# Will this change to a Trainium2 kernel pass its check?

The kernel runs 3 model parts in a row (tinystar, lstm, stablelm) on the 8 cores of one Trainium2 chip. It is written with Tile and Bass and kept as a source tree under src/, which a build step joins into one file. The check builds it, runs it in the instruction-level simulator with the race detector on, and compares the outputs with a reference. The source before the change passes.

## The change

~~~diff
--- a/src/common/order.py
+++ b/src/common/order.py
@@ -28,6 +28,7 @@
 class Section:
     def __init__(self, lanes, name):
         self.lanes, self.name, self.keys, self.credits, self.arrivals = lanes, name, {}, {}, {}
+        self.ends, self.hands = {}, []
         self.pe, self.act, self.dve, self.pool, self.sp = lanes.pe, lanes.act, lanes.dve, lanes.pool, lanes.sp
     def _all(self):
         return [self.pe, self.act, self.dve, self.pool, self.sp, *self.lanes.dmas]
@@ -37,8 +38,10 @@
         self.guard = self.lanes.tc.tile_critical(name=self.name, done=self.keys)
         self.guard.__enter__()
         return self
-    def done(self, lane, *tensors, at=None):
-        self.keys.setdefault((lane.sem, lane.n if at is None else at), []).extend(t[:] for t in tensors)
+    def done(self, lane, *tensors):
+        self.ends.setdefault(lane, {}).update((t.name, t) for t in tensors)
+    def hand(self, lane, *tensors, skip=0):
+        self.hands.append((lane, lane.n + skip, tensors))
     def give(self, what, lane, n=None):
         self.credits.setdefault(what, []).append((lane, lane.n if n is None else n))
     def claim(self, lane, *what):
@@ -55,8 +58,10 @@
         return n
     def __exit__(self, *args):
         if args[0] is None:
+            for lane, n, tensors in self.hands:
+                self.keys.setdefault((lane.sem, min(n, lane.n)), []).extend(t[:] for t in tensors)
             for lane in self._all():
                 if lane.n:
-                    self.keys.setdefault((lane.sem, lane.n), [])
+                    self.keys.setdefault((lane.sem, lane.n), []).extend(t[:] for t in self.ends.get(lane, {}).values())
         return self.guard.__exit__(*args)
 
--- a/src/common/stream.py
+++ b/src/common/stream.py
@@ -9,7 +9,7 @@
     def __init__(self, tensors):
         self.tensors, self.put, self.got = tensors, 0, 0
     def free(self, s, *tensors):
-        s.done(s.pe, *tensors)
+        s.hand(s.pe, *tensors)
         for t in tensors:
             s.give(t.name, s.pe)
     def load(self, view):
@@ -37,7 +37,7 @@
             s.claim(s.sp, *load.names)
             for out, in_ in load.copies:
                 s.load(lane, out, in_)
-            s.done(lane, load.tensor)
+            s.hand(lane, load.tensor)
             s.arrivals.setdefault(load.tensor.name, []).append((lane, lane.n))
             self.sent += 1
 
--- a/src/lstm/cell.py
+++ b/src/lstm/cell.py
@@ -23,7 +23,8 @@
                              skip_group_check=True)
         last = nc.tensor.matmul(out, lhsT=p.b_in[:, q * P:(q + 1) * P], rhs=c.ones[:, 0:len(steps) * SEQS], start=False, stop=False,
                                 skip_group_check=True)
-    s.done(s.pe, p.w_in, p.b_in, p.xs[i], c.ones, arena.pairs[i % 2], at=s.pe.mark(last))
+    s.pe.mark(last)
+    s.done(s.pe, p.w_in, p.b_in, p.xs[i], c.ones, arena.pairs[i % 2])
 def back(s, arena, p, i, t, state):
     nc, gates = s.lanes.nc, gates_of(arena, i)
     for q in (IN, FORGET, OUT, CELL):
@@ -33,8 +34,8 @@
                                     stop=k == KT - 1, skip_group_check=True)
             if q == IN and k == 0:
                 first = s.pe.mark(last)
-    s.done(s.pe, p.w_back, arena.pairs[i % 2], at=s.pe.mark(last))
-    return first, s.pe.n
+    s.done(s.pe, p.w_back, arena.pairs[i % 2])
+    return first, s.pe.mark(last)
 def advance(s, arena, p, i, t, ready):
     nc, gates = s.lanes.nc, gates_of(arena, i)
     view = gates.rearrange("p (q n) -> p q n", n=PITCH)[:, :, t * SEQS:(t + 1) * SEQS]
@@ -43,6 +44,7 @@
     sig = s.act.mark(nc.scalar.activation(p.gate[:, 0:3, :], view[:, 0:3, :], Act.Sigmoid))
     tan = s.act.mark(nc.scalar.activation(p.gate[:, CELL, :], view[:, CELL, :], Act.Tanh))
     s.give(("gates", i % 2), s.act, tan)
+    s.hand(s.act, arena.pairs[i % 2])
     s.dve.wait(s.act, sig)
     s.dve.mark(nc.vector.tensor_tensor(p.prod[:, 1, :], p.gate[:, FORGET, :], old[:], Alu.mult))
     s.dve.wait(s.act, tan)
@@ -52,8 +54,8 @@
     s.act.wait(s.dve, n)
     n = s.act.mark(nc.scalar.activation(p.prod[:, 0, :], new[:], Act.Tanh))
     s.dve.wait(s.act, n)
-    s.done(s.act, p.prod, new)
+    s.hand(s.act, p.gate, p.prod, new)
     s.dve.mark(nc.vector.tensor_tensor(p.send[t][:], p.gate[:, OUT, :], p.prod[:, 0, :], Alu.mult))
-    s.done(s.dve, p.gate, p.prod, p.send[t], *p.cell)
-    s.done(s.act, p.gate, arena.pairs[i % 2])
+    s.hand(s.dve, p.send[t])
+    s.hand(s.dve, p.gate, p.prod, *p.cell, skip=1)
 
--- a/src/lstm/plan.py
+++ b/src/lstm/plan.py
@@ -21,8 +21,9 @@
         self.w_own = const.take("ls_w_own", [P, KT, P], BF16)
         self.b_in = const.take("ls_b_in", [1, 4 * P], BF16)
         self.b_own = const.take("ls_b_own", [P, 1], F32)
-        self.w_in = arena.region("ring").take("ls_w_in", [P, KT, 4 * P], BF16)
-        self.w_back = arena.region("ring", skip=9 * 1024).take("ls_w_back", [P, KT, 4 * P], BF16)
+        raw = arena.region("raw")
+        self.w_in = raw.take("ls_w_in", [P, KT, 4 * P], BF16)
+        self.w_back = raw.take("ls_w_back", [P, KT, 4 * P], BF16)
         self.h0 = [arena.region("ring", skip=(8 + 9 * i) * 1024).take(f"ls_h0{i}", [SEQS, HID // 2], BF16) for i in range(2)]
         late = arena.region("ring", skip=62 * 1024)
         self.c0 = late.take("ls_c0", [SEQS, P], BF16)
--- a/src/lstm/project.py
+++ b/src/lstm/project.py
@@ -23,7 +23,8 @@
     s.give(bank, s.act, s.act.mark(nc.scalar.copy(p.y1[i][:].rearrange("p t u -> p (t u)"), ps)))
     s.done(s.pe, p.w_own, p.state[i], p.yt, c.ident, arena.pairs[bank // 2])
     s.done(s.dve, p.yt, p.b_own, p.xown, arena.pairs[bank // 2])
-    s.done(s.act, p.y1[i], arena.pairs[bank // 2])
+    s.hand(s.act, p.y1[i])
+    s.done(s.act, arena.pairs[bank // 2])
 def first_rows(s, arena, c, p, bank):
     nc = s.lanes.nc
     ps = arena.bank16(bank)[:, 0:P]
@@ -32,5 +33,5 @@
     s.dve.wait(s.pe, n)
     s.give(bank, s.dve, s.dve.mark(nc.vector.tensor_copy(p.first[:], ps)))
     s.done(s.pe, p.yt)
-    s.done(s.dve, p.first)
+    s.hand(s.dve, p.first)
 
--- a/src/schedule.py
+++ b/src/schedule.py
@@ -23,9 +23,9 @@
     w_q, w_k, w_v, w_o = stablelm_load.weights(ins, sl)
     slots = ts.slots.tensors
     w_back, w_in, h0a, h0b, c0, *rest = lstm_load.loads(ins, c, ls)
-    start = [w_v.over(slots[6]), w_in.over(slots[0]), w_back.over(slots[1]), h0a.over(slots[0]), h0b.over(slots[1]), c0.over(slots[6]), *rest]
+    start = [*rest, c0.over(slots[6]), w_v.over(slots[6]), h0a.over(slots[0]), w_q.over(slots[0]), h0b.over(slots[1]), w_k.over(slots[1])]
     wkv, w_q1, w_o1 = second[:3]
-    return [*first, *keys[0], *keys[1], wkv, w_q1, w_o1, *second[3:9], w_q, w_k, *keys[2], *keys[3], *second[9:], *keys[4], *start,
+    return [*first, *keys[0], *keys[1], wkv, w_q1, w_o1, *second[3:9], w_back, w_in, *keys[2], *keys[3], *second[9:], *keys[4], *start,
             *(half for pair in keys[5:] for half in pair), *values, w_o]
 def run(tc, ins, outs):
     nc = tc.nc
--- a/src/stablelm/attend.py
+++ b/src/stablelm/attend.py
@@ -120,5 +120,6 @@
         s.dve.wait(s.pe, n)
         s.dve.mark(nc.vector.tensor_copy(p.mixt[half][:].rearrange("p u b -> p (u b)"), out))
         s.done(s.pe, p.m1, p.stack, p.mixb, self.c.ident, *self.arena.pairs[0:2])
-        s.done(s.dve, p.mix32, p.mixb, p.mixt[half], p.stat, p.qkv, *self.arena.pairs[0:2])
+        s.hand(s.dve, p.mixt[half])
+        s.done(s.dve, p.mix32, p.mixb, p.stat, p.qkv, *self.arena.pairs[0:2])
 
--- a/src/stablelm/plan.py
+++ b/src/stablelm/plan.py
@@ -1,7 +1,7 @@
 from src.common.types import BF16, F32, P
 from src.stablelm.config import BATCH, CHUNK, GROUPS, HALF, HEADS, KT, OWN, PER, ROT, RUN
 KB = 1024
-VALUES = (("ring", 18 * KB), ("ring", 27 * KB), ("ring", 36 * KB), ("ring", 45 * KB), ("raw", 0), ("raw", 8 * KB), ("ring", 54 * KB), ("ring", 0))
+VALUES = (("ring", 18 * KB), ("ring", 27 * KB), ("ring", 36 * KB), ("ring", 45 * KB), ("raw", 0), ("ring", 0), ("ring", 54 * KB), ("raw", 8 * KB))
 class Plan:
     def __init__(self, arena):
         const = arena.region("const", skip=14 * KB + 512)
@@ -13,9 +13,7 @@
         self.stack = const.take("sl_stack", [P, OWN // HEADS], BF16)
         self.place = const.take("sl_place", [P, PER], F32)
         self.quarter = const.take("sl_quarter", [P, GROUPS], F32)
-        raw = arena.region("raw")
-        self.w = [raw.take(f"sl_w{n}", [P, KT, OWN], BF16) for n in "qk"]
-        self.w.append(arena.region("ring", skip=54 * KB).take("sl_wv", [P, KT, OWN], BF16))
+        self.w = [arena.region("ring", skip=skip * KB).take(f"sl_w{n}", [P, KT, OWN], BF16) for n, skip in (("q", 0), ("k", 9), ("v", 54))]
         self.w_o = arena.region("ring", skip=9 * KB).take("sl_w_o", [P, KT, OWN], BF16)
         keys = arena.region("keys")
         self.keys = [keys.take(f"sl_k{i}", [P, CHUNK, RUN], BF16) for i in range(BATCH // CHUNK)]
--- a/src/tinystar/project.py
+++ b/src/tinystar/project.py
@@ -26,7 +26,8 @@
     n = chain(s, out, lambda k: p.wkv[l][:, k, :], p, tiles)
     s.dve.wait(s.pe, n)
     s.dve.mark(s.lanes.nc.vector.tensor_scalar(p.kv[:], out, p.vec[l][:, B_KV:B_KV + 1], None, Alu.add))
-    s.done(s.dve, p.kv, arena.pairs[0])
+    s.hand(s.dve, p.kv)
+    s.done(s.dve, arena.pairs[0])
     s.done(s.pe, p.wkv[l], arena.pairs[0])
 def queries(s, arena, p, l, w, tiles):
     nc = s.lanes.nc
~~~

## Review

src/common/order.py is the file where done, hand and the exit of a Section change. How do lanes, marks, waits and keys work there?

~~~text
$ cat -n src/common/order.py | sed -n '1,75p'
1	class Lane:
2	    def __init__(self, engine, sem):
3	        self.engine, self.sem, self.n, self.seen = engine, sem, 0, {}
4	    def mark(self, inst, by=1):
5	        inst.then_inc(self.sem, by)
6	        self.n += by
7	        return self.n
8	    def wait(self, other, n):
9	        if n > self.seen.get(other, 0):
10	            self.engine.wait_ge(other.sem, n)
11	            self.seen[other] = n
12	    def wait_self(self):
13	        self.wait(self, self.n)
14	class Lanes:
15	    def __init__(self, tc):
16	        nc = tc.nc
17	        self.tc, self.nc = tc, nc
18	        self.pe = Lane(nc.tensor, tc.alloc_semaphore("lane_pe"))
19	        self.act = Lane(nc.scalar, tc.alloc_semaphore("lane_act"))
20	        self.dve = Lane(nc.vector, tc.alloc_semaphore("lane_dve"))
21	        self.pool = Lane(nc.gpsimd, tc.alloc_semaphore("lane_pool"))
22	        self.sp = Lane(nc.sync, None)
23	        self.dmas = []
24	    def dma(self, name):
25	        lane = Lane(None, self.tc.alloc_semaphore(name))
26	        self.dmas.append(lane)
27	        return lane
28	class Section:
29	    def __init__(self, lanes, name):
30	        self.lanes, self.name, self.keys, self.credits, self.arrivals = lanes, name, {}, {}, {}
31	        self.pe, self.act, self.dve, self.pool, self.sp = lanes.pe, lanes.act, lanes.dve, lanes.pool, lanes.sp
32	    def _all(self):
33	        return [self.pe, self.act, self.dve, self.pool, self.sp, *self.lanes.dmas]
34	    def __enter__(self):
35	        for lane in self._all():
36	            lane.n, lane.seen = 0, {}
37	        self.guard = self.lanes.tc.tile_critical(name=self.name, done=self.keys)
38	        self.guard.__enter__()
39	        return self
40	    def done(self, lane, *tensors, at=None):
41	        self.keys.setdefault((lane.sem, lane.n if at is None else at), []).extend(t[:] for t in tensors)
42	    def give(self, what, lane, n=None):
43	        self.credits.setdefault(what, []).append((lane, lane.n if n is None else n))
44	    def claim(self, lane, *what):
45	        for one in what:
46	            for other, n in self.credits.pop(one, ()):
47	                lane.wait(other, n)
48	    def arrived(self, lane, tensor):
49	        for dma, n in self.arrivals.get(tensor.name, ()):
50	            lane.wait(dma, n)
51	    def load(self, lane, out, in_, *tensors, engine=None):
52	        n = lane.mark((engine or self.lanes.nc.sync).dma_start(out=out, in_=in_), 16)
53	        if tensors:
54	            self.done(lane, *tensors)
55	        return n
56	    def __exit__(self, *args):
57	        if args[0] is None:
58	            for lane in self._all():
59	                if lane.n:
60	                    self.keys.setdefault((lane.sem, lane.n), [])
61	        return self.guard.__exit__(*args)
~~~

order.py lines 34-61 showed that a Section zeroes each lane, and that done keys tensors by semaphore and count for tile_critical. The change makes done mean the lane's final count. Which lines in src/ call done, free, Section or tile_critical?

~~~text
$ grep -rnE '\.done\(|\.free\(|Section\(|tile_critical|\.sent|at=' src
src/duet.py:64:        with Section(lanes, "wait") as s:
src/duet.py:70:        with Section(lanes, "last_rows") as s:
src/duet.py:71:            self.stream.pump(s, len(self.stream.loads) - self.stream.sent)
src/duet.py:77:        with Section(lanes, "decode") as s:
src/tinystar/start.py:28:    s.done(s.dve, gap, p.mask, p.maskt, c.core)
src/tinystar/start.py:29:    s.done(s.act, p.maskt, arena.pairs[3])
src/tinystar/start.py:30:    s.done(s.pe, arena.pairs[3])
src/tinystar/start.py:37:    with Section(lanes, "start") as s:
src/tinystar/start.py:46:        s.done(s.dve, p.xn, *p.x)
src/tinystar/start.py:48:        s.done(s.pe, arena.pairs[2], c.ident)
src/tinystar/start.py:49:        s.done(s.dve, arena.pairs[2])
src/tinystar/start.py:52:    with Section(lanes, "masks") as s:
src/tinystar/start.py:55:        s.done(s.pe, p.mask, c.ident)
src/tinystar/start.py:57:    with Section(lanes, "vectors") as s:
src/tinystar/start.py:59:        s.done(s.pe, arena.pairs[2], c.ident)
src/tinystar/start.py:60:        s.done(s.dve, arena.pairs[2])
src/tinystar/project.py:29:    s.done(s.dve, p.kv, arena.pairs[0])
src/tinystar/project.py:30:    s.done(s.pe, p.wkv[l], arena.pairs[0])
src/tinystar/project.py:46:            s.done(lane, arena.pairs[1 + n // 2])
src/tinystar/project.py:47:    p.slots.free(s, w)
src/tinystar/project.py:48:    s.done(s.pe, p.ht, *arena.pairs[1:])
src/tinystar/project.py:49:    s.done(s.dve, p.qt, p.vec[l])
src/tinystar/project.py:50:    s.done(s.act, p.qt, p.vec[l])
src/tinystar/project.py:53:    with Section(lanes, f"project{l}") as s:
src/tinystar/project.py:57:        s.done(s.dve, p.mv, p.xn, *p.x)
src/tinystar/project.py:59:        s.done(s.pe, p.xn, c.ident)
src/tinystar/project.py:61:        s.done(s.dve, p.ht, p.rstd)
src/tinystar/project.py:62:        s.done(s.act, p.ht)
src/tinystar/ffn.py:36:                p.slots.free(s, weights[t // 6])
src/tinystar/ffn.py:46:    with Section(lanes, f"out{l}") as s:
src/tinystar/ffn.py:49:        p.slots.free(s, w_o)
src/tinystar/ffn.py:52:        s.done(s.pe, p.mix, p.rows[l], c.ones, pairs[1])
src/tinystar/ffn.py:53:        s.done(s.dve, pairs[1], *p.x)
src/tinystar/ffn.py:55:    with Section(lanes, f"ffn{l}") as s:
src/tinystar/ffn.py:59:        s.done(s.dve, p.mv, p.xn)
src/tinystar/ffn.py:62:        s.done(s.pe, p.ht, p.xn, pairs[0], pairs[2], pairs[3])
src/tinystar/ffn.py:63:        s.done(s.act, p.ht, p.hid, p.vec[l], pairs[0], pairs[2], pairs[3])
src/tinystar/ffn.py:67:        p.slots.free(s, *downs)
src/tinystar/ffn.py:68:        s.done(s.pe, p.hid, p.rows[l], pairs[1], c.ident, c.ones)
src/tinystar/ffn.py:70:        s.done(s.dve, p.ht, p.vec[l], pairs[1], pairs[3], *p.x)
(123 lines in all)
~~~

The change reorders the load list of src/schedule.py. What are first, keys, second, values and the run function there?

~~~text
$ cat -n src/schedule.py | sed -n '1,50p'
1	from src.common.arena import Arena
2	from src.common.consts import Consts
3	from src.common.exchange import Exchange
4	from src.common.order import Lanes, Section
5	from src.common.stream import Stream
6	from src.duet import Duet
7	from src.outputs import PARTS, Outputs
8	from src.lstm import load as lstm_load
9	from src.lstm.config import STEPS
10	from src.lstm.plan import Plan as LstmPlan
11	from src.stablelm import load as stablelm_load
12	from src.stablelm.keys import Keys
13	from src.stablelm.plan import Plan as StablelmPlan
14	from src.tinystar import layers as tinystar
15	from src.tinystar import load as tinystar_load
16	from src.tinystar.plan import Plan as TinystarPlan
17	SENDS = 2 + STEPS + STEPS + 1 + PARTS + STEPS // 2 + 2 + 1
18	def all_loads(ins, c, ts, ls, sl):
19	    first, second = tinystar_load.loads(ins, ts, 0), tinystar_load.loads(ins, ts, 1)
20	    halves = stablelm_load.cache(sl.keys, ins["stablelm_k_past"], 2)
21	    keys = [halves[i:i + 2] for i in range(0, len(halves), 2)]
22	    values = stablelm_load.cache(sl.values, ins["stablelm_v_past"], 2)
23	    w_q, w_k, w_v, w_o = stablelm_load.weights(ins, sl)
24	    slots = ts.slots.tensors
25	    w_back, w_in, h0a, h0b, c0, *rest = lstm_load.loads(ins, c, ls)
26	    start = [w_v.over(slots[6]), w_in.over(slots[0]), w_back.over(slots[1]), h0a.over(slots[0]), h0b.over(slots[1]), c0.over(slots[6]), *rest]
27	    wkv, w_q1, w_o1 = second[:3]
28	    return [*first, *keys[0], *keys[1], wkv, w_q1, w_o1, *second[3:9], w_q, w_k, *keys[2], *keys[3], *second[9:], *keys[4], *start,
29	            *(half for pair in keys[5:] for half in pair), *values, w_o]
30	def run(tc, ins, outs):
31	    nc = tc.nc
32	    arena, lanes = Arena(nc), Lanes(tc)
33	    ts, ls, sl = TinystarPlan(arena), LstmPlan(arena), StablelmPlan(arena)
34	    outputs = Outputs(nc, outs)
35	    c = Consts(lanes, arena)
36	    stream = Stream(lanes)
37	    stream.add(all_loads(ins, c, ts, ls, sl))
38	    keys = Keys(lanes, arena, c, sl)
39	    buffers = [*(t[:] for t in (*ts.kvall, *ls.xt, *ls.state, sl.x, *sl.mixall, sl.y2all)), *outputs.buffers()]
40	    vectors = lanes.dma("sl_vectors")
41	    with Exchange(tc, SENDS, buffers) as exchange:
42	        def between():
43	            with Section(lanes, "sl_small") as s:
44	                stablelm_load.small(s, ins, sl, vectors)
45	        def before_last():
46	            with Section(lanes, "sl_columns") as s:
47	                stablelm_load.columns(s, arena, c, sl, 4)
48	        tinystar.run(lanes, arena, c, ts, stream, exchange, ins, between, before_last, keys)
49	        Duet(lanes, arena, c, ls, sl, keys, stream, exchange).run(ts.x, outputs)
50	    nc.sync.dma_start(out=outs[2][:, :], in_=sl.y2all[:].rearrange("b r n -> b (r n)"))
~~~

The change replaces done with hand in free and pump of src/common/stream.py. How do slots, over, names and pump work?

~~~text
$ cat -n src/common/stream.py | sed -n '1,42p'
1	RING = 10
2	class Load:
3	    def __init__(self, tensor, *copies):
4	        self.tensor, self.copies, self.names = tensor, copies, [tensor.name]
5	    def over(self, *tensors):
6	        self.names += [t.name for t in tensors]
7	        return self
8	class Slots:
9	    def __init__(self, tensors):
10	        self.tensors, self.put, self.got = tensors, 0, 0
11	    def free(self, s, *tensors):
12	        s.done(s.pe, *tensors)
13	        for t in tensors:
14	            s.give(t.name, s.pe)
15	    def load(self, view):
16	        self.put += 1
17	        t = self.tensors[(self.put - 1) % len(self.tensors)]
18	        return Load(t, (t[:], view))
19	    def halves(self, low, high):
20	        load = self.load(low)
21	        half = load.tensor.shape[0] // 2
22	        return Load(load.tensor, (load.tensor[0:half], low), (load.tensor[half:], high))
23	    def take(self):
24	        self.got += 1
25	        return self.tensors[(self.got - 1) % len(self.tensors)]
26	class Stream:
27	    def __init__(self, lanes):
28	        self.lanes = lanes
29	        self.rings = [lanes.dma(f"ring{i}") for i in range(RING)]
30	        self.loads, self.sent = [], 0
31	    def add(self, loads):
32	        self.loads += loads
33	    def pump(self, s, n=1):
34	        for load in self.loads[self.sent:self.sent + n]:
35	            lane = self.rings[self.sent % RING]
36	            s.sp.wait(lane, lane.n)
37	            s.claim(s.sp, *load.names)
38	            for out, in_ in load.copies:
39	                s.load(lane, out, in_)
40	            s.done(lane, load.tensor)
41	            s.arrivals.setdefault(load.tensor.name, []).append((lane, lane.n))
42	            self.sent += 1
~~~

The change moves ls_w_in and ls_w_back to raw in src/lstm/plan.py. Which tensors lie in ring there?

~~~text
$ cat -n src/lstm/plan.py | sed -n '1,30p'
1	from src.common.types import BF16, F32, P
2	from src.lstm.config import FT, HID, KT, PER, SEQS, STEPS
3	class Plan:
4	    def __init__(self, arena):
5	        early = arena.region("act", skip=3072)
6	        self.xt = [early.take(f"ls_xt{n}", [P, 8, FT * PER], BF16) for n in range(STEPS)]
7	        act = arena.region("act", skip=12 * 1024)
8	        self.state = [act.take(f"ls_state{i}", [P, 2, KT, SEQS], BF16) for i in range(4)]
9	        self.h0t = act.take("ls_h0t", [P, KT, SEQS], BF16)
10	        self.xs = [act.take(f"ls_xs{i}", [P, 2, FT, SEQS], BF16) for i in range(4)]
11	        self.xown = act.take("ls_xown", [P, STEPS, SEQS], BF16)
12	        self.send = [act.take(f"ls_send{i}", [P, SEQS], BF16) for i in range(2)]
13	        self.cell = [act.take(f"ls_cell{i}", [P, SEQS], F32) for i in range(2)]
14	        self.gate = act.take("ls_gate", [P, 4, SEQS], F32)
15	        self.prod = act.take("ls_prod", [P, 2, SEQS], F32)
16	        self.xsend = act.take("ls_xsend", [P, STEPS, FT, PER], BF16)
17	        self.yt = act.take("ls_yt", [P, 2, SEQS], BF16)
18	        self.y1 = [act.take(f"ls_y1{i}", [SEQS, 2, P], BF16) for i in range(4)]
19	        self.y0 = arena.region("act", skip=46080).take("y0", [P, FT * P], BF16)
20	        const = arena.region("const", skip=11 * 1024)
21	        self.w_own = const.take("ls_w_own", [P, KT, P], BF16)
22	        self.b_in = const.take("ls_b_in", [1, 4 * P], BF16)
23	        self.b_own = const.take("ls_b_own", [P, 1], F32)
24	        self.w_in = arena.region("ring").take("ls_w_in", [P, KT, 4 * P], BF16)
25	        self.w_back = arena.region("ring", skip=9 * 1024).take("ls_w_back", [P, KT, 4 * P], BF16)
26	        self.h0 = [arena.region("ring", skip=(8 + 9 * i) * 1024).take(f"ls_h0{i}", [SEQS, HID // 2], BF16) for i in range(2)]
27	        late = arena.region("ring", skip=62 * 1024)
28	        self.c0 = late.take("ls_c0", [SEQS, P], BF16)
29	        self.b_row = late.take("ls_b_row", [1, P], BF16)
30	        self.first = late.take("ls_first", [P, P], BF16)
~~~

schedule.py line 16 imports the tinystar plan, and line 24 takes the slots from it. Who occupies the slots in the tinystar plan?

~~~text
$ cat -n src/tinystar/plan.py | sed -n '1,41p'
1	from src.common.stream import Slots
2	from src.common.types import BF16, F32, P
3	from src.tinystar.config import B_Q, D, E, FFN, GROUPS, JT, KT, LAYERS, VECTORS
4	class Plan:
5	    def __init__(self, arena):
6	        act = arena.region("act")
7	        self.x = [act.take(f"ts_x{h}", [P, D // 2], F32) for h in range(2)]
8	        self.kvall = [act.take("ts_kvall0", [P, 8, P], BF16)]
9	        self.wkv = [act.take("ts_wkv0", [P, KT, P], BF16)]
10	        act = arena.region("act", skip=12 * 1024)
11	        self.kvall.append(act.take("ts_kvall1", [P, 8, P], BF16))
12	        self.wkv.append(act.take("ts_wkv1", [P, KT, P], BF16))
13	        self.xn = act.take("ts_xn", [P, D], BF16)
14	        self.ht = act.take("ts_ht", [P, KT, P], BF16)
15	        self.qt = act.take("ts_qt", [P, GROUPS, 512], BF16)
16	        self.kt = act.take("ts_kt", [P, JT, P], BF16)
17	        self.kv = act.take("ts_kv", [P, P], BF16)
18	        self.vrow = act.take("ts_vrow", [P, JT, P], BF16)
19	        self.vt = act.take("ts_vt", [P, JT, E], BF16)
20	        self.st = act.take("ts_st", [P, 2, 6], F32)
21	        self.mv = act.take("ts_mv", [P, 2], F32)
22	        self.rstd = act.take("ts_rstd", [P, 1], F32)
23	        self.top = act.take("ts_top", [P, 12], BF16)
24	        self.pt = [act.take(f"ts_pt{i}", [P, 512], BF16) for i in range(4)]
25	        self.ones = act.take("ts_ones", [P, E], BF16)
26	        self.inv = act.take("ts_inv", [P, 4], F32)
27	        self.diag = act.take("ts_diag", [P, 4, P], BF16)
28	        self.wide = act.take("ts_wide", [E, 512], F32)
29	        self.mix = act.take("ts_mix", [P, KT, P], BF16)
30	        self.hid = act.take("ts_hid", [P, FFN // P, P], BF16)
31	        const = arena.region("const", skip=2048)
32	        self.mask = const.take("ts_mask", [P, 2 * P], BF16)
33	        late = arena.region("act", skip=43904)
34	        assert act.at <= late.at
35	        self.maskt = late.take("ts_maskt", [P, 2, 4, P], BF16)
36	        self.rows = [const.take(f"ts_rows{l}", [1, 2 * D], BF16) for l in range(LAYERS)]
37	        self.vrows = [const.take(f"ts_vrows{l}", [VECTORS - B_Q, P], BF16) for l in range(LAYERS)]
38	        self.vec16 = [const.take(f"ts_vec16{l}", [P, B_Q], BF16) for l in range(LAYERS)]
39	        self.vec = [const.take(f"ts_vec{l}", [P, VECTORS], F32) for l in range(LAYERS)]
40	        ring = arena.region("ring")
41	        self.slots = Slots([ring.take(f"ts_w{i}", [P, 6, D], BF16) for i in range(7)])
~~~

schedule.py lines 27-29 split second at indexes 3 and 9. The slots each load uses depend on the file src/tinystar/load.py. In what order are slots filled per layer?

~~~text
$ cat -n src/tinystar/load.py | sed -n '1,45p'
1	import concourse.bass as bass
2	from src.common.stream import Load
3	from src.common.types import P, Alu
4	from src.tinystar.config import B_A, B_KV, B_M, B_Q, B_UP, D, E, G_A, G_M, HEADS, KT, SCALE
5	def first(s, ins, c, p, lane):
6	    view = ins["tinystar_x"].rearrange("(i c) d -> i c d", c=8)[:, bass.ds(c.pid, 1), :]
7	    return s.load(lane, p.xn[:], view.rearrange("i c d -> i (c d)"), p.xn)
8	def key_value_weights(ins, p, l):
9	    view = lambda name: ins[name][l, :, :].rearrange("(p k) n -> p k n", k=KT)
10	    return Load(p.wkv[l], (p.wkv[l][:, :, 0:E], view("tinystar_w_k")), (p.wkv[l][:, :, E:P], view("tinystar_w_v")))
11	def vectors(s, ins, p, l, lane):
12	    load = lambda out, in_: s.load(lane, out, in_, engine=None if l else s.lanes.nc.scalar)
13	    for at, name in ((G_A, "g_a"), (B_A, "b_a"), (G_M, "g_m"), (B_M, "b_m")):
14	        load(p.vec16[l][:, at:at + KT], ins["tinystar_" + name][l, :].rearrange("(p k) -> p k", k=KT))
15	    load(p.vec16[l][:, B_UP:B_Q].rearrange("p (b k) -> p b k", k=KT), ins["tinystar_b_up"][l, :].rearrange("(b p k) -> p b k", p=P, k=KT))
16	    heads = ins["tinystar_b_q"][l, :].rearrange("(h e) -> h e", e=E)
17	    for h, name in enumerate(("b_k", "b_v")):
18	        cols = slice(h * E, (h + 1) * E)
19	        load(p.vrows[l][0:HEADS, cols], heads)
20	        load(p.vrows[l][HEADS:HEADS + 1, cols], ins["tinystar_" + name][l:l + 1, :])
21	    for h, name in enumerate(("b_o", "b_down")):
22	        load(p.rows[l][0:1, h * D:(h + 1) * D], ins["tinystar_" + name][l:l + 1, :])
23	    s.done(lane, p.vrows[l], p.rows[l], p.vec16[l])
24	def vector_columns(s, arena, c, p, l, bank, lane):
25	    nc = s.lanes.nc
26	    n = HEADS + 1
27	    ps = arena.bank16(bank)[:, 0:n]
28	    s.pe.wait(lane, lane.n)
29	    k = s.pe.mark(nc.tensor.transpose(ps, p.vrows[l][:], c.ident[0:n, 0:n]))
30	    s.done(s.pe, p.vrows[l])
31	    s.dve.wait(lane, lane.n)
32	    s.dve.mark(nc.vector.tensor_copy(p.vec[l][:, 0:B_Q], p.vec16[l][:]))
33	    s.dve.wait(s.pe, k)
34	    s.dve.mark(nc.vector.tensor_scalar(p.vec[l][:, B_Q:B_KV], ps[:, 0:HEADS], SCALE, None, Alu.mult))
35	    s.dve.mark(nc.vector.tensor_copy(p.vec[l][:, B_KV:B_KV + 1], ps[:, HEADS:n]))
36	    s.done(s.dve, p.vec[l], p.vec16[l])
37	def blocks(ins, p, l):
38	    view = lambda name: ins[name][l, :, :].rearrange("(p k) n -> p k n", k=KT)
39	    up = view("tinystar_w_up")
40	    down = ins["tinystar_w_down"][l, :, :].rearrange("(b p k) n -> b p k n", p=P, k=KT)
41	    w_o = ins["tinystar_w_o"][l, :, :].rearrange("(u k e) n -> u e k n", u=2, e=E)
42	    loads = [p.slots.load(view("tinystar_w_q")), p.slots.halves(w_o[0], w_o[1])]
43	    return loads + [p.slots.load(up[:, :, b * D:(b + 1) * D]) for b in range(4)] + [p.slots.load(down[b]) for b in range(4)]
44	def loads(ins, p, l):
45	    return [key_value_weights(ins, p, l), *blocks(ins, p, l)]
~~~

schedule.py line 25 unpacks the lstm loads as w_back, w_in, h0a, h0b, c0 and rest, and line 26 names over() slots for w_in, w_back, h0a, h0b and c0, not for rest. What does src/lstm/load.py load, and is there a fixed order?

~~~text
$ cat -n src/lstm/load.py | sed -n '1,18p'
1	import concourse.bass as bass
2	from src.common.stream import Load
3	from src.common.types import P
4	from src.lstm.config import GATES, HID
5	def gate_columns(pid, w, src):
6	    view = src.rearrange("(k p) (g c u) -> p g c k u", p=P, g=4, c=8)
7	    return Load(w, *((w[:, :, q * P:(q + 1) * P], view[:, g, bass.ds(pid, 1), :, :].rearrange("p c k u -> p (c k) u")) for q, g in enumerate(GATES)))
8	def own(pid, view):
9	    return view[:, bass.ds(pid, 1)]
10	def loads(ins, c, p):
11	    bias = ins["lstm_b_in"].rearrange("(o g c u) -> o g c u", o=1, g=4, c=8)
12	    b_in = Load(p.b_in, *((p.b_in[:, q * P:(q + 1) * P], bias[:, g, bass.ds(c.pid, 1), :].rearrange("o c u -> o (c u)")) for q, g in enumerate(GATES)))
13	    c0 = own(c.pid, ins["lstm_c0"].rearrange("b (c u) -> b c u", c=8)).rearrange("b c u -> b (c u)")
14	    b_row = own(c.pid, ins["lstm_b_o"].rearrange("(o c n) -> o c n", o=1, c=8)).rearrange("o c n -> o (c n)")
15	    w_own = own(c.pid, ins["lstm_w_o"].rearrange("(k p) (c u) -> p c k u", p=P, c=8)).rearrange("p c k u -> p (c k) u")
16	    h0 = [Load(t, (t[:], ins["lstm_h0"][:, i * HID // 2:(i + 1) * HID // 2])) for i, t in enumerate(p.h0)]
17	    return [gate_columns(c.pid, p.w_back, ins["lstm_w_back"]), gate_columns(c.pid, p.w_in, ins["lstm_w_in"]), *h0, Load(p.c0, (p.c0[:], c0)),
18	            Load(p.b_row, (p.b_row[:], b_row)), b_in, Load(p.w_own, (p.w_own[:], w_own))]
~~~

Hazards: (a) b_row lies at ring 62 KB inside slots[6] and now precedes the loads naming slots[6]; (b) w_q and w_k over slots with h0 tails; (c) skip=1 counts; (d) final-count keys. The grep of done and free listed src/tinystar/ffn.py. Which pumps and frees decide (a) in ffn.py?

~~~text
$ cat -n src/tinystar/ffn.py | sed -n '1,70p'
1	from src.common import norm
2	from src.common.order import Section
3	from src.common.types import P, Act, Alu
4	from src.tinystar.config import B_M, B_UP, D, EPS, FFN, G_M, HALF, KT
5	from src.tinystar.project import normed
6	UP_BANKS = (4, 5, 0, 1, 4, 5)
7	def residual(s, arena, c, p, l, lhs, weights, row, ready):
8	    nc, n = s.lanes.nc, 6 * len(weights)
9	    for h in range(2):
10	        cols, out = slice(h * HALF, (h + 1) * HALF), arena.bank(2 + h)[:, 0:HALF]
11	        for k in range(n):
12	            ready(k)
13	            s.arrived(s.pe, weights[k // 6])
14	            nc.tensor.matmul(out, lhsT=lhs[:, k, :], rhs=weights[k // 6][:, k % 6, cols], start=k == 0, stop=False)
15	        bias = p.rows[l][:, row + cols.start:row + cols.stop]
16	        m = s.pe.mark(nc.tensor.matmul(out, lhsT=c.ones[:, 0:P], rhs=bias, start=False, stop=True))
17	        s.dve.wait(s.pe, m)
18	        s.dve.mark(nc.vector.tensor_tensor(p.x[h][:], p.x[h][:], out, Alu.add))
19	        s.dve.wait_self()
20	        s.dve.mark(nc.vector.bn_stats(p.st[:, h, :], p.x[h][:]))
21	def up(s, arena, p, l, weights, tiles):
22	    nc, groups = s.lanes.nc, []
23	    for g, bank in enumerate(UP_BANKS):
24	        s.claim(s.pe, bank)
25	        if g >= 4:
26	            s.pe.wait(s.act, groups[g - 4])
27	        for i in range(4):
28	            t = 4 * g + i
29	            w = weights[t // 6][:, :, t % 6::6]
30	            for k in range(KT):
31	                s.pe.wait(*tiles[k])
32	                last = nc.tensor.matmul(arena.bank(bank)[:, i * P:(i + 1) * P], lhsT=w[:, k, :], rhs=p.ht[:, k, :], start=k == 0, stop=k == KT - 1)
33	            if i == 3 or t % 6 == 5:
34	                n = s.pe.mark(last)
35	            if t % 6 == 5:
36	                p.slots.free(s, weights[t // 6])
37	        s.act.wait(s.pe, n)
38	        for i in range(4):
39	            t = 4 * g + i
40	            n = s.act.mark(nc.scalar.activation(p.hid[:, t, :], arena.bank(bank)[:, i * P:(i + 1) * P], Act.Gelu_apprx_tanh,
41	                                                bias=p.vec[l][:, B_UP + t:B_UP + t + 1]))
42	        groups.append(n)
43	    return groups
44	def run(lanes, arena, c, p, l, cached, stream, loads):
45	    pairs = arena.pairs
46	    with Section(lanes, f"out{l}") as s:
47	        w_o = p.slots.take()
48	        residual(s, arena, c, p, l, p.mix, [w_o], 0, lambda k: None)
49	        p.slots.free(s, w_o)
50	        stream.pump(s, loads[0])
51	        norm.finish_stats(s, p, EPS)
52	        s.done(s.pe, p.mix, p.rows[l], c.ones, pairs[1])
53	        s.done(s.dve, pairs[1], *p.x)
54	    norm.power(lanes, c, p)
55	    with Section(lanes, f"ffn{l}") as s:
56	        if l:
57	            cached.turn(s, 3, (s.act,))
58	        tiles = normed(s, arena, c, p, l, G_M, B_M)
59	        s.done(s.dve, p.mv, p.xn)
60	        ups = [p.slots.take() for _ in range(4)]
61	        groups = up(s, arena, p, l, ups, tiles)
62	        s.done(s.pe, p.ht, p.xn, pairs[0], pairs[2], pairs[3])
63	        s.done(s.act, p.ht, p.hid, p.vec[l], pairs[0], pairs[2], pairs[3])
64	        stream.pump(s, loads[1])
65	        downs = [p.slots.take() for _ in range(4)]
66	        residual(s, arena, c, p, l, p.hid, downs, D, lambda k: s.pe.wait(s.act, groups[k // 4]))
67	        p.slots.free(s, *downs)
68	        s.done(s.pe, p.hid, p.rows[l], pairs[1], c.ident, c.ones)
69	        norm.finish_stats(s, p, EPS)
70	        s.done(s.dve, p.ht, p.vec[l], pairs[1], pairs[3], *p.x)
~~~

stream.py lines 33-42 showed that a load waits for credits of its own names alone. At which lines of src/ is pump called, and with what counts?

~~~text
$ grep -rnE 'pump\(|\.claim\(|\.arrived\(|turn\(' src
src/duet.py:10:    def turn(self, n):
src/duet.py:11:        return lambda s: self.keys.turn(s, n)
src/duet.py:12:    def pump(self, n):
src/duet.py:13:        return lambda s: self.stream.pump(s, n)
src/duet.py:43:            (self.pump(1), self.second_drive, self.own_inputs(0), self.by_step(2), self.by_step(3), self.drive(1, low), self.turn(1)),
src/duet.py:44:            (self.pump(1), self.own_inputs(1), self.drive(1, high), self.turn(3)),
src/duet.py:45:            (self.pump(1), self.project(0), self.first_rows, self.by_step(4), self.by_step(5), self.drive(2, low), self.turn(2)),
src/duet.py:46:            (self.pump(1), self.own_inputs(2), self.drive(2, high), self.statistics, self.by_step(6), self.by_step(7), self.turn(3)),
src/duet.py:47:            (self.pump(1), self.own_inputs(3), self.turned, self.drive(3, low), self.turn(2)),
src/duet.py:48:            (self.pump(1), self.drive(3, high), self.qkv(0)),
src/duet.py:49:            (self.pump(1), self.qkv(1), self.project(1), self.turn(1)),
src/duet.py:50:            (self.pump(1), self.qkv(2), self.project(2)),
src/duet.py:65:            self.keys.turn(s, 5)
src/duet.py:71:            self.stream.pump(s, len(self.stream.loads) - self.stream.sent)
src/duet.py:72:            self.keys.turn(s, 32 - self.keys.next)
src/tinystar/start.py:39:        stream.pump(s, 2)
src/tinystar/project.py:12:        n = norm.turn(s, c, 6 + h, ps, [p.xn[:, k::KT] for k in range(3 * h, 3 * h + 3)], ready)
src/tinystar/project.py:35:        s.claim(s.pe, 2 + n)
src/tinystar/project.py:55:            cached.turn(s, 3, (s.act,))
src/tinystar/ffn.py:13:            s.arrived(s.pe, weights[k // 6])
src/tinystar/ffn.py:24:        s.claim(s.pe, bank)
src/tinystar/ffn.py:50:        stream.pump(s, loads[0])
src/tinystar/ffn.py:57:            cached.turn(s, 3, (s.act,))
src/tinystar/ffn.py:64:        stream.pump(s, loads[1])
src/tinystar/attend.py:64:    def turn(self, g, j):
src/tinystar/attend.py:140:        stream.pump(s, loads)
src/tinystar/attend.py:150:                a.turn(g, j)
src/common/norm.py:17:def turn(s, c, bank, ps, tiles, ready):
src/common/norm.py:18:    s.claim(s.pe, bank)
src/common/stream.py:33:    def pump(self, s, n=1):
src/common/stream.py:37:            s.claim(s.sp, *load.names)
src/lstm/project.py:10:    s.claim(s.pe, bank)
src/lstm/project.py:30:    s.claim(s.pe, bank)
src/lstm/cell.py:18:    s.claim(s.pe, ("inputs", i), ("gates", i % 2))
src/stablelm/attend.py:73:        s.claim(s.pe, 4 + g)
src/stablelm/attend.py:79:            s.arrived(s.pe, values)
src/stablelm/heads.py:15:        n = norm.turn(s, c, 6 + h, ps, [p.xn[:, k * P:(k + 1) * P] for k in range(4 * h, 4 * h + 4)], ready[h])
src/stablelm/heads.py:26:    s.claim(s.pe, bank)
src/stablelm/heads.py:77:        s.claim(s.pe, 6 + u)
src/stablelm/heads.py:90:    s.claim(s.pe, 6)
(43 lines in all)
~~~

ffn.py lines 50 and 64 pump loads[0] and loads[1], whose values come from a caller; schedule.py line 14 imports src/tinystar/layers.py. How many loads does each layer's section send?

~~~text
$ cat -n src/tinystar/layers.py | sed -n '1,17p'
1	from src.tinystar import attend, ffn, project, start
2	from src.tinystar.config import E, LAYERS
3	def run(lanes, arena, c, p, stream, exchange, ins, between, before_last, keys):
4	    gap, vectors = start.run(lanes, arena, c, p, stream, ins)
5	    for l in range(LAYERS):
6	        project.run(lanes, arena, c, p, l, keys)
7	        exchange.gather(p.kvall[l][:], p.kv[:])
8	        if l == 0:
9	            start.later(lanes, arena, c, p, ins, gap, vectors)
10	        attend.run(lanes, arena, c, p, l, stream, (7, 12)[l])
11	        if l == 0:
12	            start.second_vectors(lanes, arena, c, p)
13	            lanes.nc.gpsimd.memset(p.qt[E:E + 1, :, :], 0.0)
14	            between()
15	        else:
16	            before_last()
17	        ffn.run(lanes, arena, c, p, l, keys, stream, ((1, 8), (1, 12))[l])
~~~

layers.py lines 10-17 gave pumps 7, 12, (1, 8) and (1, 12): down3, keys4, then b_row go out in ffn1 while slots[6], the second up block, may still be read. For the race hazard, do other lines of src/ make SP wait, or use slots[6] or b_row outside those already read?

~~~text
$ grep -rnE 'sp\.wait|b_row|slots\[|slots\.(take|load|halves|free)' src
src/duet.py:23:            s.sp.wait(s.dve, s.dve.n)
src/tinystar/project.py:47:    p.slots.free(s, w)
src/tinystar/project.py:60:        queries(s, arena, p, l, p.slots.take(), tiles)
src/tinystar/ffn.py:36:                p.slots.free(s, weights[t // 6])
src/tinystar/ffn.py:47:        w_o = p.slots.take()
src/tinystar/ffn.py:49:        p.slots.free(s, w_o)
src/tinystar/ffn.py:60:        ups = [p.slots.take() for _ in range(4)]
src/tinystar/ffn.py:65:        downs = [p.slots.take() for _ in range(4)]
src/tinystar/ffn.py:67:        p.slots.free(s, *downs)
src/tinystar/attend.py:139:        s.sp.wait(s.pe, a.scored[0])
src/tinystar/load.py:42:    loads = [p.slots.load(view("tinystar_w_q")), p.slots.halves(w_o[0], w_o[1])]
src/tinystar/load.py:43:    return loads + [p.slots.load(up[:, :, b * D:(b + 1) * D]) for b in range(4)] + [p.slots.load(down[b]) for b in range(4)]
src/schedule.py:26:    start = [w_v.over(slots[6]), w_in.over(slots[0]), w_back.over(slots[1]), h0a.over(slots[0]), h0b.over(slots[1]), c0.over(slots[6]), *rest]
src/common/stream.py:36:            s.sp.wait(lane, lane.n)
src/common/consts.py:20:            s.sp.wait(s.pool, n)
src/lstm/start.py:42:        n = s.pe.mark(nc.tensor.transpose(ps[:, SEQS:SEQS + 1], p.b_row[:], c.ident[0:1, 0:1]))
src/lstm/start.py:47:        s.done(s.pe, *p.h0, p.c0, p.b_row, c.ident, arena.pairs[2])
src/lstm/plan.py:29:        self.b_row = late.take("ls_b_row", [1, P], BF16)
src/lstm/steps.py:19:        s.sp.wait(s.pe, first)
src/lstm/load.py:14:    b_row = own(c.pid, ins["lstm_b_o"].rearrange("(o c n) -> o c n", o=1, c=8)).rearrange("o c n -> o (c n)")
src/lstm/load.py:18:            Load(p.b_row, (p.b_row[:], b_row)), b_in, Load(p.w_own, (p.w_own[:], w_own))]
~~~

The grep showed the direct sp.wait calls in src/, and b_row's load without any over() of its own; SP also waits through claim (stream.py line 37, order.py lines 44-47). Hazard (a) should therefore fire in ffn1, while the remaining hazards are weighed below it.

## Verdict

1. The change reorders start, swaps ring and raw tenants, and moves done keys.
2. Main risk: lstm/plan.py 27-29 puts b_row at ring 62 KB plus 256 bytes, inside slots[6] (54-63 KB, tinystar/plan.py 40-41). Load.py 42-43 makes slots[6] layer 1's second up block and slots[5] its first.
3. Before, w_v.over(slots[6]) preceded rest, so SP claimed that block's credit (stream.py 36-37) before b_row. Now *rest leads and c0.over(slots[6]) follows b_row.
4. Pumps total 2+7+1+8+12+1=31 before ffn1's second pump (start.py 39, layers.py 10, 17), so that pump sends indexes 31-42: down3, two keys4 halves, b_row at 34. Down3 claims slots[5] alone, given at t=5 (ffn.py 35-36). Ring lane 4 has count 0, so the pump itself emits no wait on that lane for b_row. PE reads slots[6] at t=6-11, including the k=5 columns that b_row overwrites. This should fire.
5. w_q and w_k follow h0a and h0b, whose over() claims slots[0] and slots[1]: closed. w_in and w_back enter raw in attend1, before any other raw tenant: closed.
6. Key counts: min(n, lane.n) stays reachable; skip=1 only delays. Attend's mixt hand was not opened, so it stays open, of low weight.

Forecast: data race.

## The check

~~~text
tile_stack_tinystar_lstm_stablelm.py: 33 modules, 1512 lines
E   concourse.bass_interp.WorkerRaceCondition: Worker process crashed during simulation: 1 (exit code 1), 2 (exit code 1), 3 (exit code 1), 4 (exit code 1), 5 (exit code 1), 6 (exit code 1), 7 (exit code 1), 8 (exit code 1)
E   Worker 1 raised bass_rust.RaceCondition: Single-core race (core 0)
E   WRITE(timed_kernel/ls_b_row_177) without proper synchronization with prior op READ(timed_kernel/ts_w6_137) which is PE instruction #813, but this WRITE is only synchronized with PE instructions through #807. The current op is SDMA packets on HWDGE queue of SP (qSPDynamicHW) engines 0 (#66 on engine 0).
E   Prior Instruction I-1877 :  PE Matmult out=[dt.float32@banks45_set+768:[[1024, 128], [1, 128]]] in=[dt.bfloat16@timed_kernel/ts_ht_101_set+640:[[768, 128], [1, 128]], dt.bfloat16@timed_kernel/ts_w6_137_set+3840:[[4608, 128], [6, 128]]] start_tensor_calc=False stop_tensor_calc=True tile_size=(128, 128) tile_position=(0, 0)  layer=timed_kernel
E   Current Instruction I-2011 :  SP DMACopy wait:S[ring4]>=96 out=[dt.bfloat16@timed_kernel/ls_b_row_177_set:[[128, 1], [1, 128]], R64[SP_bcreg0_lo:SP_bcreg0_hi]] in=[dt.bfloat16@lstm_b_o_set:R[SP_tmp_5247][[128, 1], [1, 128]], R64[SP_bcreg0_lo:SP_bcreg0_hi]] queue=qSPDynamicHW mode=Copy oob_is_err=True cce_op=AluOpType.bypass single_packet=False ant_dge_precooked=True  update:S[ring4]+=16 layer=timed_kernel
E   Prior READ AP: PhysicalAccessPattern(ap=[[4608, 128], [6, 128]], offset=3840, dtype=dt.bfloat16, dynamic_ap_info=None, memref='timed_kernel/ts_w6_137', memsetref='timed_kernel/ts_w6_137_set', shape_register=None, bass_ap=None)
E   Current WRITE AP: PhysicalAccessPattern(ap=[[128, 1], [1, 128]], offset=0, dtype=dt.bfloat16, dynamic_ap_info=None, memref='timed_kernel/ls_b_row_177', memsetref='timed_kernel/ls_b_row_177_set', shape_register=None, bass_ap=None)
E   Shadow view of prior READ:931
E   Shadow view of current WRITE:1072
E   Prior Instruction Traceback:
E     File "test_sim_stack_tinystar_lstm_stablelm.py", line 1161, in test_tile_stack_tinystar_lstm_stablelm
E       _rtest()
E     File "test_sim_stack_tinystar_lstm_stablelm.py", line 867, in test_tile_stack_tinystar_lstm_stablelm
E       _ret = tile_stack_tinystar_lstm_stablelm_kernel(tc, ins, outs)
E     File "src/main.py:9, in tile_stack_tinystar_lstm_stablelm_kernel
E       schedule__run(tc, ins, outs)
E     File "src/schedule.py:48, in schedule__run
E       tinystar_layers__run(lanes, arena, c, ts, stream, exchange, ins, between, before_last, keys)
E     File "src/tinystar/layers.py:17, in tinystar_layers__run
E       tinystar_ffn__run(lanes, arena, c, p, l, keys, stream, ((1, 8), (1, 12))[l])
E     File "src/tinystar/ffn.py:61, in tinystar_ffn__run
E       groups = tinystar_ffn__up(s, arena, p, l, ups, tiles)
E     File "src/tinystar/ffn.py:32, in tinystar_ffn__up
E       last = nc.tensor.matmul(arena.bank(bank)[:, i * common_types__P:(i + 1) * common_types__P], lhsT=w[:, k, :], rhs=p.ht[:, k, :], start=k == 0, stop=k == tinystar_config__KT - 1)
E   Current Instruction Traceback:
E     File "test_sim_stack_tinystar_lstm_stablelm.py", line 1161, in test_tile_stack_tinystar_lstm_stablelm
E       _rtest()
E     File "test_sim_stack_tinystar_lstm_stablelm.py", line 867, in test_tile_stack_tinystar_lstm_stablelm
E       _ret = tile_stack_tinystar_lstm_stablelm_kernel(tc, ins, outs)
E     File "src/main.py:9, in tile_stack_tinystar_lstm_stablelm_kernel
E       schedule__run(tc, ins, outs)
E     File "src/schedule.py:48, in schedule__run
E       tinystar_layers__run(lanes, arena, c, ts, stream, exchange, ins, between, before_last, keys)
E     File "src/tinystar/layers.py:17, in tinystar_layers__run
E       tinystar_ffn__run(lanes, arena, c, p, l, keys, stream, ((1, 8), (1, 12))[l])
E     File "src/tinystar/ffn.py:64, in tinystar_ffn__run
E       stream.pump(s, loads[1])
E     File "src/common/stream.py:39, in pump
E       s.load(lane, out, in_)
E     File "src/common/order.py:55, in load
E       n = lane.mark((engine or self.lanes.nc.sync).dma_start(out=out, in_=in_), 16)
E   caused by RuntimeError: in instruction I-2011: OpDebugInfo(OpDebugInfoData { op_name: None, tensorizer_id: None, filename: Some("tile_stack_tinystar_lstm_stablelm.py"), lineno: Some(104), bass_funcname: Some("common_order__Section.load"), kernel_name: Some("test_tile_stack_tinystar_lstm_stablelm:timed_kernel"), 
E   (The other workers' errors are in this exception's `raised`, and on stderr.)
1 failed
~~~

## Finding the cause

The check answered with a race: ls_b_row's write by SP in ffn1 against PE's read of ts_w6, PE covered through #807 where #813 was needed. The mixt key in src/stablelm/attend.py stayed open. Does the DVE copy into mixt[half] precede its new key?

~~~text
$ cat -n src/stablelm/attend.py | sed -n '64,125p'
64	        for h, (lane, do) in enumerate(((s.act, nc.scalar.copy), (s.dve, nc.vector.tensor_copy)) * 2):
65	            rows = slice(h * PER, (h + 1) * PER)
66	            lane.wait(s.dve, s.dve.n if lane is s.act and h == 0 else 0)
67	            n = lane.mark(do(out[rows, h], src[rows]))
68	            self.spreads.setdefault(g, {})[lane] = n
69	        s.done(s.act, p.turned, p.stat, p.weights, p.back, p.px[g])
70	        s.done(s.dve, p.turned, p.stat, p.weights, p.back, p.px[g])
71	    def mix(self, g):
72	        s, nc, p = self.s, self.nc, self.p
73	        s.claim(s.pe, 4 + g)
74	        for lane, n in self.spreads[g].items():
75	            s.pe.wait(lane, n)
76	        ps = self.arena.bank(4 + g)[:, 0:8 * PER]
77	        for b in range(g * PER, (g + 1) * PER):
78	            values, at = p.values[b // CHUNK], b % PER * 8
79	            s.arrived(s.pe, values)
80	            for pair in range(2):
81	                last = nc.tensor.matmul(ps[:, at:at + 8], lhsT=values[:, b % CHUNK, pair * P:(pair + 1) * P], rhs=p.px[g][:, pair, :, b % PER],
82	                                        start=at == 0 and pair == 0, stop=b % PER == PER - 1 and pair == 1, skip_group_check=True)
83	        self.mixed[g] = s.pe.mark(last)
84	        s.done(s.pe, p.px[g], self.arena.pairs[2 + g // 2], *p.values[2 * g:2 * g + 2])
85	    def take(self, g):
86	        s, nc, p = self.s, self.nc, self.p
87	        src = self.arena.bank(4 + g)[:, 0:8 * PER].rearrange("p (b h s) -> p s h b", h=HEADS, s=2)
88	        counts = []
89	        for t, (lane, do) in enumerate(((s.act, nc.scalar.copy), (s.dve, nc.vector.tensor_copy))):
90	            lane.wait(s.pe, self.mixed[g])
91	            rows = slice(t * E, (t + 1) * E)
92	            counts.append((lane, lane.mark(do(p.m1[rows, :, g * PER:(g + 1) * PER], src[rows, t]))))
93	            s.done(lane, p.m1, self.arena.pairs[2 + g // 2])
94	        self.taken[g] = counts
95	    def new_weights(self, half):
96	        rows = slice(half * 64, half * 64 + 64)
97	        self.s.dve.wait_self()
98	        self.regrouped = regroup(self.s, self.p, self.arena.bank(2 + half), self.p.stat[:, 5, :], self.p.stat[:, 6, :], half, rows)
99	    def finish(self, half):
100	        s, nc, p = self.s, self.nc, self.p
101	        rows = slice(half * 64, half * 64 + 64)
102	        for lane, n in (*self.taken[2 * half], *self.taken[2 * half + 1]):
103	            s.pe.wait(lane, n)
104	        ps = self.arena.bank(half)[rows, 0:OWN]
105	        for h in range(HEADS):
106	            last = nc.tensor.matmul(ps[:, h * E:(h + 1) * E], lhsT=p.m1[:, h, rows], rhs=p.stack[:], start=h == 0, stop=h == 3, skip_group_check=True)
107	        n = s.pe.mark(last)
108	        heads = lambda t: t.rearrange("p (h e) -> p h e", e=E)
109	        new = heads(p.qkv[rows, 2 * OWN:])
110	        s.dve.wait_self()
111	        s.dve.mark(nc.vector.tensor_tensor(heads(p.mix32[rows, :]), new, p.stat[rows, 6, :].unsqueeze(2).to_broadcast([64, HEADS, E]), Alu.mult))
112	        s.dve.wait_self()
113	        s.dve.wait(s.pe, n)
114	        n = s.dve.mark(nc.vector.tensor_tensor(p.mixb[rows, :], p.mix32[rows, :], ps, Alu.add))
115	        s.pe.wait(s.dve, n)
116	        out = self.arena.bank16(2 + half)[:, 0:P]
117	        for u in range(2):
118	            last = nc.tensor.transpose(out[:, u * 64:(u + 1) * 64], p.mixb[rows, u * P:(u + 1) * P], self.c.ident[rows, rows])
119	        n = s.pe.mark(last)
120	        s.dve.wait(s.pe, n)
121	        s.dve.mark(nc.vector.tensor_copy(p.mixt[half][:].rearrange("p u b -> p (u b)"), out))
122	        s.done(s.pe, p.m1, p.stack, p.mixb, self.c.ident, *self.arena.pairs[0:2])
123	        s.hand(s.dve, p.mixt[half])
124	        s.done(s.dve, p.mix32, p.mixb, p.stat, p.qkv, *self.arena.pairs[0:2])
~~~

The tracebacks of the race output pass through src/schedule.py, where all_loads sets the load order. The list order of the changed file now sends rest before c0. How do lines 18-30 of src/schedule.py read after the change?

~~~text
$ cat -n src/schedule.py | sed -n '18,30p'
18	def all_loads(ins, c, ts, ls, sl):
19	    first, second = tinystar_load.loads(ins, ts, 0), tinystar_load.loads(ins, ts, 1)
20	    halves = stablelm_load.cache(sl.keys, ins["stablelm_k_past"], 2)
21	    keys = [halves[i:i + 2] for i in range(0, len(halves), 2)]
22	    values = stablelm_load.cache(sl.values, ins["stablelm_v_past"], 2)
23	    w_q, w_k, w_v, w_o = stablelm_load.weights(ins, sl)
24	    slots = ts.slots.tensors
25	    w_back, w_in, h0a, h0b, c0, *rest = lstm_load.loads(ins, c, ls)
26	    start = [*rest, c0.over(slots[6]), w_v.over(slots[6]), h0a.over(slots[0]), w_q.over(slots[0]), h0b.over(slots[1]), w_k.over(slots[1])]
27	    wkv, w_q1, w_o1 = second[:3]
28	    return [*first, *keys[0], *keys[1], wkv, w_q1, w_o1, *second[3:9], w_back, w_in, *keys[2], *keys[3], *second[9:], *keys[4], *start,
29	            *(half for pair in keys[5:] for half in pair), *values, w_o]
30	def run(tc, ins, outs):
~~~

attend.py lines 119-124 showed the copy into mixt[half] marked on DVE just before its hand; later writes in other sections were not shown. schedule.py line 26 showed *rest ahead of c0. Does claiming slots[6] through c0 before b_row remove the reported pair and let the run finish?

The message names SP's write of ls_b_row in ffn1 against PE's read of ts_w6 by instruction #813, while the write waits for PE only through #807. lstm/plan.py lines 27-29 place b_row 256 bytes past ring 62 KB, inside slots[6] at 54-63 KB. The pump in ffn.py line 64 starts with down3, which claims slots[5], credited after the first up block; b_row names nothing but itself, and stream.py line 37 claims by name. The second up block, which reads slots[6] in ffn.py line 32, may still run. Before the change w_v.over(slots[6]) stood ahead of *rest and made SP wait for that block. The new start in schedule.py line 26 puts *rest ahead of c0, the first load in start that names slots[6].

~~~diff
--- a/src/schedule.py
+++ b/src/schedule.py
@@ -23,7 +23,7 @@
     w_q, w_k, w_v, w_o = stablelm_load.weights(ins, sl)
     slots = ts.slots.tensors
     w_back, w_in, h0a, h0b, c0, *rest = lstm_load.loads(ins, c, ls)
-    start = [*rest, c0.over(slots[6]), w_v.over(slots[6]), h0a.over(slots[0]), w_q.over(slots[0]), h0b.over(slots[1]), w_k.over(slots[1])]
+    start = [c0.over(slots[6]), *rest, w_v.over(slots[6]), h0a.over(slots[0]), w_q.over(slots[0]), h0b.over(slots[1]), w_k.over(slots[1])]
     wkv, w_q1, w_o1 = second[:3]
     return [*first, *keys[0], *keys[1], wkv, w_q1, w_o1, *second[3:9], w_back, w_in, *keys[2], *keys[3], *second[9:], *keys[4], *start,
             *(half for pair in keys[5:] for half in pair), *values, w_o]
~~~

The check likely passes. SP claims the slots[6] credit through c0, so b_row, b_in, w_own and w_v are issued after the second up block has been read. The number of loads and the section that sends each stay the same.

~~~text
tile_stack_tinystar_lstm_stablelm.py: 33 modules, 1512 lines
Relative error of output 0 in the simulator: 4.693e-03
Relative error of output 1 in the simulator: 4.977e-03
Relative error of output 2 in the simulator: 6.113e-03
1 passed
~~~

## Why

In src/schedule.py the change put *rest, which begins with ls_b_row, ahead of c0.over(slots[6]). ls_b_row lies at ring 62 KB plus 256 bytes, inside ts_w6, but its load names only itself, so Stream.pump claims no ts_w6 credit for it. In ffn1, SP had waited for the first up block through down3's claim on ts_w5, while PE could still read ts_w6 for the second. The RaceCondition named that pair: the write was synchronized through PE #807, the read was #813. Moving only c0.over(slots[6]) ahead of *rest gave a pass, which bears this out.

In these runs the ls_b_row load, which does not name ts_w6, raced when it stood ahead of both c0 and w_v, the loads of start with over(slots[6]), and held when it followed at least one of them.

Read before the verdict: src/common/order.py:1-75, src/schedule.py:1-50, src/common/stream.py:1-42, src/lstm/plan.py:1-30, src/tinystar/plan.py:1-41, src/tinystar/load.py:1-45, src/lstm/load.py:1-18, src/tinystar/ffn.py:1-70, src/tinystar/layers.py:1-17.
